# Will this change to a Trainium2 kernel pass its check?

The kernel runs 3 model parts in a row (fastc, vitl, phimoe) on the 8 cores of one Trainium2 chip. It is written with Tile and Bass and kept as a source tree under src/, which a build step joins into one file. The check builds it, runs it in the instruction-level simulator with the race detector on, and compares the outputs with a reference. The source before the change passes.

## The change

~~~diff
--- a/src/schedule.py
+++ b/src/schedule.py
@@ -69,10 +69,11 @@
     with opened(m, [h.last_got[:, :, :]], 1, "last") as cc:
         project(m, v, h, own)
         last_to_all(m, h, cc)
+    stream.start(17, behind=(h.last_got,))
     with opened(m, [h.shares[:, :, :]], 1) as cc:
         last_mlp(m, v, h, own)
         cc.send(shares_to_all(h))
-    stream.start(16, 17, 18, behind=(h.shares,))
+    stream.start(16, 18, behind=(h.shares,))
     return own
 def phimoe(m, v, h, own):
     y1, y2 = [(t[:, :, :], t[:, 0, :]) for t in v.y1_all], (h.y2_all[:, :, :], h.y2_all[:, 0, :])
~~~

## Review

The change moves stream.start of entry 17 ahead of the last_mlp step in src/schedule.py, with h.last_got in place of h.shares as its guard. Which lines over src/ name stream, last_got and shares?

~~~text
$ grep -rnE 'stream|last_got|shares' src
src/vitl/last.py:12:                last = nc.tensor.matmul(ps[j], lhsT=v.up[0][:, k, 128 * j : 128 * j + 128], rhs=h.last_got[:, k, :], start=k == 0, stop=k == 7)
src/vitl/last.py:16:        done.at(pe.now(), h.last_got, v.up[0])
src/vitl/project.py:60:    cc.from_core(m, 7, h.last_got[:, :, :], h.last_send[:, :, :])
src/vitl/state.py:5:from src.common.stream import Batch
src/vitl/state.py:9:    def __init__(self, m, stream):
src/vitl/state.py:37:        self.raw, self.folded = (stream.place(n, 6, b, k, width) for n, b, k, width in (("vl_raw", 0, 24, 128), ("vl_folded", 6144, 4, 384)))
src/vitl/state.py:39:        stream.load("vl_raw", 6, self.raw, [(self.raw[:, 8 * j + 4 * h : 8 * j + 4 * h + 4, :], i["vitl_w_" + k][512 * h : 512 * h + 512, :].rearrange("(p k) n -> p k n", k=4))
src/vitl/state.py:41:        self.wo = stream.add("vl_wo", 7, 0, i["vitl_w_o"])
src/vitl/state.py:43:        self.up = [stream.place(f"vl_up{j}", 8 + j, 0, 8, 1024) for j in range(4)]
src/vitl/state.py:44:        self.down = [stream.place(f"vl_down{j}", 12 + j, 0, 8, 1024) for j in range(3)] + [at("vl_down3", [128, 8, 1024], BF16)]
src/vitl/state.py:47:            stream.load(f"vl_up{j}", 8 + j, self.up[j], [(self.up[j][:, :, 128 * t : 128 * (t + n)], up[:, :, m.ds(u * 512, 128 * n)]) for t, u, n in parts])
src/vitl/state.py:48:            stream.load(f"vl_down{j}", 12 + j, self.down[j], [(self.down[j][:, t : t + n, :], down[:, m.ds(u * 4, n), :]) for t, u, n in parts])
src/schedule.py:3:from src.common.stream import Stream
src/schedule.py:15:from src.phimoe.rows import shares_to_all
src/schedule.py:25:def fastc(m, f, v, h, stream):
src/schedule.py:26:    start(m, f, stream)
src/schedule.py:35:    stream.start(3, 4, 5, 6, behind=(f.kT, f.V))
src/schedule.py:39:    stream.start(8, 9, behind=(f.mix_got,))
src/schedule.py:43:        stream.start(10, 11)
src/schedule.py:52:def vitl(m, f, v, h, stream, y0_all):
src/schedule.py:55:    stream.start(12, behind=v.c_all)
src/schedule.py:59:    stream.start(7, 13, 14)
src/schedule.py:67:    stream.start(15, behind=(v.mix_got,))
src/schedule.py:69:    with opened(m, [h.last_got[:, :, :]], 1, "last") as cc:
src/schedule.py:72:    with opened(m, [h.shares[:, :, :]], 1) as cc:
src/schedule.py:74:        cc.send(shares_to_all(h))
src/schedule.py:75:    stream.start(16, 17, 18, behind=(h.shares,))
src/schedule.py:97:    stream = Stream(m)
src/schedule.py:98:    f, v, h = Fastc(m, stream), Vitl(m, stream), Phimoe(m, stream)
src/schedule.py:101:        fastc(m, f, v, h, stream)
src/schedule.py:102:        phimoe(m, v, h, vitl(m, f, v, h, stream, y0_all))
src/common/memory.py:110:    "ph_last_got": (28672, "project", "mlp"),
src/common/memory.py:118:    "ph_shares": (22528, "mlp", "pattend"),
src/common/exchange.py:47:def opened(m, outs, sends, stream=None):
src/common/exchange.py:48:    with m.tc.collective(replica_groups=EVERYONE, shared_outs=outs, sems=sends, stream=stream) as cc:
src/phimoe/rows.py:4:def shares_to_all(h):
src/phimoe/rows.py:5:    return to_all(h.shares[:, :, :], h.share[:, :], "R p f -> S p R f")
src/phimoe/rows.py:11:        last = nc.tensor.matmul(y1, lhsT=m.const.ident[:, :], rhs=h.shares[:, r, :], start=r == 0, stop=r == 7)
src/phimoe/state.py:4:from src.common.stream import Batch
src/phimoe/state.py:7:    def __init__(self, m, stream):
(62 lines in all)
~~~

The grep listed the calls of stream.start in src/schedule.py and the placement of ph_last_got in src/common/memory.py. What order of steps does src/schedule.py set around lines 52 to 80?

~~~text
$ cat -n src/schedule.py | sed -n '1,80p'
1	from src.common.exchange import in_written_order, on_core_0, opened
2	from src.common.names import BF16, SP
3	from src.common.stream import Stream
4	from src.fastc import attend as fc_attend
5	from src.fastc.conv import conv
6	from src.fastc.config import EPS
7	from src.fastc.ffn import ffn, then_norm
8	from src.fastc.final import rows_plan, second_group, store_rows, then_out, to_next, turn_out
9	from src.fastc.qkv import queries_keys, to_heads, values, values_to_heads
10	from src.fastc.start import Meanwhile, load_small, other_diagonals, start
11	from src.fastc.state import Fastc
12	from src.phimoe import attend as ph_attend
13	from src.phimoe.leave import collect, leave, mix_to_all
14	from src.phimoe.prepare import prepare, turn_keys
15	from src.phimoe.rows import shares_to_all
16	from src.phimoe.state import Phimoe
17	from src.vitl import attend as vl_attend
18	from src.vitl.config import PIECES
19	from src.vitl.enter import enter
20	from src.vitl.fold import Fold, fold_bias_now
21	from src.vitl.last import last_mlp
22	from src.vitl.mlp import Own, rest
23	from src.vitl.project import last_to_all, project, turn_bias
24	from src.vitl.state import Vitl
25	def fastc(m, f, v, h, stream):
26	    start(m, f, stream)
27	    ffn(m, f, f.xin, "f1", f.f1up, f.f1down, Meanwhile(m, f), then_norm(m, f, EPS), 3)
28	    with opened(m, [f.qT[0:64, :], f.kT[0:64, :]], 2) as cc:
29	        queries_keys(m, f)
30	        cc.send(*to_heads(f))
31	    with opened(m, [f.V[:, :, 0:64]], 3, "values") as cc:
32	        values(m, f)
33	        cc.send(*values_to_heads(f))
34	    other_diagonals(m, f)
35	    stream.start(3, 4, 5, 6, behind=(f.kT, f.V))
36	    with opened(m, [f.mix_got[0:84, :, :]], 1) as cc:
37	        fc_attend.attend(m, f)
38	        cc.send(fc_attend.to_owners(f))
39	    stream.start(8, 9, behind=(f.mix_got,))
40	    load_small(m, f, v, h)
41	    with opened(m, [c[:, :, :, :] for c in v.c_all], 2) as cc:
42	        conv(m, f)
43	        stream.start(10, 11)
44	        ffn(m, f, f.x, "f2", f.f2up, f.f2down, Fold(m, v), then_out(m, f), 5)
45	        turn_out(m, f, 0)
46	        cc.send(to_next(f, v, 0))
47	        second_group(m, f)
48	        fold_bias_now(m, v)
49	        turn_keys(m, h, (0, 1))
50	        turn_out(m, f, 1)
51	        cc.send(to_next(f, v, 1))
52	def vitl(m, f, v, h, stream, y0_all):
53	    turn_bias(m, v)
54	    enter(m, v)
55	    stream.start(12, behind=v.c_all)
56	    plan, outs = rows_plan(f, v, y0_all)
57	    with opened(m, outs, 2, "aside") as cc:
58	        cc.point_to_point(m, plan, outs)
59	    stream.start(7, 13, 14)
60	    v.load_late(m, h)
61	    with opened(m, [v.mix_got[:, :, :]], 1) as cc:
62	        vl_attend.attend(m, v)
63	        cc.send(vl_attend.to_owners(v))
64	    store_rows(m, f, y0_all)
65	    prepare(m, h)
66	    turn_keys(m, h, (2, 3))
67	    stream.start(15, behind=(v.mix_got,))
68	    own = Own(m, v)
69	    with opened(m, [h.last_got[:, :, :]], 1, "last") as cc:
70	        project(m, v, h, own)
71	        last_to_all(m, h, cc)
72	    with opened(m, [h.shares[:, :, :]], 1) as cc:
73	        last_mlp(m, v, h, own)
74	        cc.send(shares_to_all(h))
75	    stream.start(16, 17, 18, behind=(h.shares,))
76	    return own
77	def phimoe(m, v, h, own):
78	    y1, y2 = [(t[:, :, :], t[:, 0, :]) for t in v.y1_all], (h.y2_all[:, :, :], h.y2_all[:, 0, :])
79	    with opened(m, [out for out, _ in y1[:2]], 2, "aside") as cc:
80	        ph_attend.attend(m, h, own)
~~~

The grep showed that Batch and Stream come from src/common/stream.py. How does start in that file use its guard argument, its ring places, its queue and its semaphores?

~~~text
$ cat -n src/common/stream.py | sed -n '1,80p'
1	from src.common.engines import section, whole
2	from src.common.memory import RING, RING_AT, SLOT
3	from src.common.names import BF16
4	def hold(m, tensors):
5	    if tensors:
6	        m.nc.sync.keepalive_nop([m.nc.sync.lower_ap(whole(t)) for t in tensors])
7	class Batch:
8	    def __init__(self, m, done, name):
9	        self.done, self.sem, self.count, self.tensors = done, m.tc.alloc_semaphore("in_" + name), 0, []
10	    def load(self, queue, tensor, *moves):
11	        for out, src in moves:
12	            queue.dma_start(out=out, in_=src).then_inc(self.sem, 16)
13	        self.count += 16 * len(moves)
14	        self.tensors.append(tensor)
15	    def end(self):
16	        self.done.more[(self.sem, self.count)] = self.tensors
17	class Stream:
18	    def __init__(self, m):
19	        self.m, self.loads, self.sems = m, {}, {}
20	    def add(self, name, slot, inner, src, group=None):
21	        t = self.place(name, slot, inner, src.shape[0] // 128, src.shape[1])
22	        self.load(name, slot, t, [(t[:, :, :], src.rearrange("(k p) n -> p k n", p=128))], group)
23	        return t
24	    def place(self, name, slot, inner, k, n):
25	        return self.m.arena.on(name, [128, k, n], BF16, RING_AT + (slot % RING) * SLOT + inner)
26	    def add_at(self, name, slot, offset, src, group=None):
27	        t = self.m.arena.on(name, [128, src.shape[0] // 128, src.shape[1]], BF16, offset)
28	        self.load(name, slot, t, [(t[:, :, :], src.rearrange("(k p) n -> p k n", p=128))], group)
29	        return t
30	    def load(self, name, slot, tensor, moves, group=None):
31	        self.loads.setdefault(slot, []).append((group or name, tensor, moves))
32	    def start(self, *slots, behind=()):
33	        with section(self.m, "load") as done:
34	            hold(self.m, behind)
35	            self.emit(done, *slots)
36	            next(iter(done.more.values())).extend(behind)
37	    def emit(self, done, *slots, first=None):
38	        for s in slots:
39	            groups = {}
40	            for group, tensor, moves in self.loads.pop(s):
41	                groups.setdefault(group, []).append((tensor, moves))
42	            for n, (group, loads) in enumerate(groups.items()):
43	                if first is not None and n >= first:
44	                    self.loads.setdefault(s, []).extend((group, *load) for load in loads)
45	                    continue
46	                sem, count = self.sem(s, group), 0
47	                for tensor, moves in loads:
48	                    for out, src in moves:
49	                        self.m.nc.sync.dma_start(out=out, in_=src).then_inc(sem, 16)
50	                        count += 16
51	                done.more[(sem, count)] = [tensor for tensor, _ in loads]
52	    def sem(self, slot, group):
53	        place, groups = slot % RING, self.sems.setdefault(slot % RING, {})
54	        names = groups.setdefault(slot, [])
55	        if group not in names:
56	            names.append(group)
57	        n = names.index(group)
58	        if (place, n) not in self.sems:
59	            self.sems[place, n] = self.m.tc.alloc_semaphore(f"in_{place}_{n}")
60	        return self.sems[place, n]
~~~

The grep showed ph_last_got at offset 28672 in src/common/memory.py. Which tiles have which offsets and lifetimes, and where does the streamed weight memory lie?

~~~text
$ cat -n src/common/memory.py | sed -n '1,80p'
1	STAGES = ("start", "ffn1", "heads", "attend", "conv", "ffn2", "out",
2	          "enter", "vattend", "keys", "project", "mlp",
3	          "pattend", "leave")
4	SLAB = 212_000
5	RING_AT, SLOT, RING = 61_440, 16_384, 8
6	FIXED_AT = RING_AT + RING * SLOT
7	PLAN = {
8	    "ident": (0, "start", "leave"),
9	    "minus": (256, "start", "keys"),
10	    "pick": (512, "start", "project"),
11	    "half": (1856, "start", "pattend"),
12	    "fc_early_rows": (2048, "start", "ffn1"),
13	    "fc_up_rows_f1": (6144, "start", "ffn1"),
14	    "fc_up_rows_f2": (7168, "start", "ffn1"),
15	    "fc_taps_rows": (3072, "start", "heads"),
16	    "fc_rows": (2432, "start", "heads"),
17	    "fc_bias_rows": (4096, "start", "ffn2"),
18	    "fc_angles": (9216, "start", "ffn1"),
19	    "fc_mix_got": (16000, "start", "conv"),
20	    "fc_n_stats": (18048, "start", "out"),
21	    "fc_n_mv": (18112, "start", "out"),
22	    "fc_n_rstd": (18144, "start", "out"),
23	    "fc_n_xn0": (18176, "start", "out"),
24	    "fc_n_xn1": (19200, "start", "out"),
25	    "fc_mask": (32704, "start", "conv"),
26	    "fc_xin0": (32768, "start", "ffn1"),
27	    "fc_xin1": (33792, "start", "ffn1"),
28	    "fc_rinv": (60896, "start", "attend"),
29	    "tops": (210976, "start", "vattend"),
30	    "fc_early_cols": (2304, "ffn1", "ffn1"),
31	    "fc_b_ups_f1": (2880, "ffn1", "ffn1"),
32	    "fc_b_ups_f2": (2944, "ffn1", "ffn2"),
33	    "fc_cols": (2688, "ffn1", "ffn2"),
34	    "fc_taps_cols": (3328, "ffn1", "heads"),
35	    "fc_trig": (8192, "ffn1", "ffn1"),
36	    "fc_x": (9856, "ffn1", "out"),
37	    "fc_hT": (20224, "ffn1", "ffn2"),
38	    "fc_diag": (21568, "ffn1", "conv"),
39	    "fc_trigT": (30784, "ffn1", "heads"),
40	    "fc_rot": (31424, "ffn1", "heads"),
41	    "fc_hid": (34816, "ffn1", "ffn1", "ffn2", "ffn2"),
42	    "fc_wqk": (40960, "ffn1", "heads"),
43	    "fc_qT": (53760, "ffn1", "attend"),
44	    "fc_kT": (56352, "ffn1", "attend"),
45	    "fc_V": (58912, "ffn1", "attend"),
46	    "fc_raw": (13952, "heads", "heads"),
47	    "fc_straight": (35328, "heads", "heads"),
48	    "fc_turned": (36608, "heads", "heads"),
49	    "fc_qk": (49152, "heads", "attend"),
50	    "fc_v0": (51712, "heads", "attend"),
51	    "fc_v1": (52736, "heads", "attend"),
52	    "fc_mix_send": (13952, "attend", "conv"),
53	    "fc_PT0": (32768, "attend", "attend"),
54	    "fc_PT1": (36224, "attend", "attend"),
55	    "fc_rest": (60256, "attend", "attend"),
56	    "fc_part": (60768, "attend", "attend"),
57	    "fc_bc_g_out": (6144, "conv", "out"),
58	    "fc_bc_b_out": (7168, "conv", "out"),
59	    "fc_gate": (32768, "conv", "conv"),
60	    "fc_u": (35456, "conv", "conv"),
61	    "vl_c_all0": (51200, "conv", "enter"),
62	    "vl_c_all1": (56320, "conv", "enter"),
63	    "vl_rows": (208896, "conv", "ffn2"),
64	    "vl_bv": (209984, "conv", "out"),
65	    "vl_gb16": (209408, "conv", "out"),
66	    "ph_rows": (210496, "conv", "keys"),
67	    "ph_flag": (209440, "conv", "mlp"),
68	    "vl_V": (13952, "ffn2", "vattend"),
69	    "vl_b_o": (25600, "ffn2", "project"),
70	    "fc_y00": (40960, "ffn2", "vattend"),
71	    "vl_qT": (43008, "ffn2", "vattend"),
72	    "vl_kT": (47104, "ffn2", "vattend"),
73	    "vl_cols": (209152, "ffn2", "project"),
74	    "vl_gain": (209920, "ffn2", "ffn2"),
75	    "vl_bv2": (210240, "ffn2", "enter"),
76	    "fc_cT0": (16064, "out", "enter"),
77	    "fc_cT1": (16704, "out", "enter"),
78	    "fc_y01": (41984, "out", "vattend"),
79	    "vl_bias": (209952, "out", "enter"),
80	    "vl_c": (2048, "enter", "enter"),
~~~

Those lines gave the order of steps, the place as slot modulo RING (8), and start holding the guard with a keepalive on nc.sync. In its method sem, entry 17 gets place 1, as does entry 9, vl_up1. Hazards so far: an overwrite of weights that are still read, wherever entry 17 lies, and semaphores of place 1 shared with entry 9. Where are entries 16, 17 and 18 declared, which tensors do they hold, and with what groups?

~~~text
$ cat -n src/phimoe/state.py | sed -n '1,75p'
1	from src.common.columns import Columns
2	from src.common.names import BF16, F32
3	from src.common.memory import FIXED_AT, RING_AT, SLOT
4	from src.common.stream import Batch
5	from src.phimoe.config import OWN, ROWS
6	class Phimoe:
7	    def __init__(self, m, stream):
8	        at, i = m.arena.at, m.ins
9	        self.cols = Columns(m, "ph", [], spare=2)
10	        self.gb_rows, self.gb = at("ph_gb_rows", [4, 1024], BF16), at("ph_gb", [128, 8, 4], F32)
11	        self.own_rows = at("ph_own_rows", [128, 32], BF16)
12	        self.ident32 = at("ident32", [128, 128], F32)
13	        self.mask = at("ph_mask", [64, OWN], F32)
14	        self.tiles16 = at("ph_tiles16", [OWN, 4, OWN], BF16)
15	        self.rot = at("ph_rot", [128, 128], BF16)
16	        self.keys, self.values = (m.arena.on("ph_" + n, [128, OWN, 2, 128], BF16, FIXED_AT + b) for n, b in (("keys", 0), ("values", 8192)))
17	        self.flag = at("ph_flag", [128, 1], F32)
18	        self.avg = at("ph_avg", [128, 128], BF16)
19	        self.last_send = at("ph_last_send", [128, 8, ROWS], BF16)
20	        self.last_got = at("ph_last_got", [128, 8, ROWS], BF16)
21	        self.last_hid = at("ph_last_hid", [128, 4, ROWS], BF16)
22	        self.last_x = at("ph_last_x", [128, 8 * ROWS], F32)
23	        self.share = at("ph_share", [128, 8 * ROWS], BF16)
24	        self.shares = at("ph_shares", [128, 8, 8 * ROWS], BF16)
25	        self.xT = at("ph_xT", [128, 8, OWN], BF16)
26	        self.c = at("ph_c", [128, 8, OWN], F32)
27	        self.sq = at("ph_sq", [128, 8, OWN], BF16)
28	        self.root = at("ph_root", [128, 2], F32)
29	        self.diag = at("ph_diag", [OWN, OWN], F32)
30	        self.ones = at("ph_ones", [OWN, 128], F32)
31	        self.cn = at("ph_cn", [128, 8, OWN], F32)
32	        self.y1T = at("ph_y1T", [128, 8, ROWS], BF16)
33	        self.scaled = at("ph_scaled", [128, 2, 8, OWN], F32)
34	        self.hT = at("ph_hT", [128, 2, 8, OWN], BF16)
35	        self.raw = at("ph_raw", [128, 5, OWN], BF16)
36	        self.qk = at("ph_qk", [128, 5, OWN], BF16)
37	        self.vT = at("ph_vT", [128, OWN], BF16)
38	        self.v_new = at("ph_v_new", [OWN, 128], BF16)
39	        self.sT = at("ph_sT", [128, 2, 64], F32)
40	        self.s_new = at("ph_s_new", [64, OWN], F32)
41	        self.P = at("ph_P", [64, 272], F32)
42	        self.Pn = at("ph_Pn", [64, 272], BF16)
43	        self.PT = at("ph_PT", [128, 2, 64], BF16)
44	        self.PT_new = at("ph_PT_new", [OWN, 64], BF16)
45	        self.stats = at("ph_stats", [64, 8], F32)
46	        self.mix = at("ph_mix", [128, 64], BF16)
47	        self.mix_all = at("ph_mix_all", [128, 8, 64], BF16)
48	        self.mixT = at("ph_mixT", [128, 16, ROWS], BF16)
49	        self.y2_all = at("ph_y2_all", [ROWS, 8, 256], BF16)
50	        self.wq, self.wk, self.wv = (self.weight(m, stream, k, s, b, i["phimoe_w_" + k]) for k, s, b in (("q", 16, 7 * SLOT), ("k", 17, 0), ("v", 17, 4096)))
51	        self.wo = stream.add_at("ph_wo", 18, RING_AT + 8192, i["phimoe_w_o"])
52	    @staticmethod
53	    def weight(m, stream, k, slot, inner, src):
54	        t = m.arena.on("ph_w" + k, [128, 16, src.shape[1]], BF16, RING_AT + inner)
55	        stream.load("ph_w" + k, slot, t, [(t[:, :, :].rearrange("p (c k) n -> p c (k n)", c=2), src.rearrange("(c p k) n -> p c (k n)", p=128, k=8))], "q" if k == "q" else "kv")
56	        return t
57	    def load_small(self, batch, m):
58	        q, i, r = m.nc.sync, m.ins, self.cols.n - 2
59	        table = m.nc.inline_tensor(m.np.array([[r == 7] for r in range(8)], dtype="float32"), name="ph_last_core")
60	        batch.load(q, self.flag, (self.flag[:, :], table[m.ds(m.pid, 1), :].to_broadcast([128, 1])))
61	        self.cols.load(batch, q, [(self.cols.rows[r + j : r + j + 1, c : c + 64], i[k]) for j, k in enumerate(("phimoe_cos", "phimoe_sin")) for c in (0, 64)])
62	    def load_late(self, batch, q, ins):
63	        batch.load(q, self.gb_rows, *[(self.gb_rows[2 * j : 2 * j + 2, :], ins["phimoe_" + k].rearrange("(c n) -> c n", c=2)) for j, k in enumerate(("g_a", "b_a"))])
64	    def load(self, m, done):
65	        for t, k in ((self.keys, "phimoe_k_past"), (self.values, "phimoe_v_past")):
66	            batch = Batch(m, done, k)
67	            batch.load(m.nc.sync, t, *[(t[:, b : b + 8, :, :], m.ins[k][b : b + 8, 0, :, :].rearrange("b (p t) e -> p b t e", p=128)) for b in range(0, OWN, 8)])
68	            batch.end()
~~~

The lines that place and load vl_up and vl_down were listed earlier: 43, 44, 47 and 48 of src/vitl/state.py. Which moves load entry 9?

~~~text
$ cat -n src/vitl/state.py | sed -n '1,75p'
1	from src.common.columns import Columns
2	from src.common.engines import section
3	from src.common.names import BF16, F32
4	from src.common.norms import Norm
5	from src.common.stream import Batch
6	from src.common.memory import RING_AT, SLOT
7	from src.vitl.config import PIECES
8	class Vitl:
9	    def __init__(self, m, stream):
10	        at, i = m.arena.at, m.ins
11	        keys = ["g_m", "b_m", "b_up", "b_q", "b_k"]
12	        self.cols = Columns(m, "vl", [(k, i["vitl_" + k]) for k in keys])
13	        self.gb16 = at("vl_gb16", [128, 2, 8], BF16)
14	        self.gain = at("vl_gain", [128, 8], F32)
15	        self.bias = at("vl_bias", [128, 2], F32)
16	        self.bv = at("vl_bv", [1, 128], BF16)
17	        self.bv2 = at("vl_bv2", [128, 128], BF16)
18	        self.rinv = at("vl_rinv", [128, 4], F32)
19	        self.c_all = [at(f"vl_c_all{j}", [128, 8, 4, 80], BF16) for j in range(2)]
20	        self.c = at("vl_c", [128, 4, 1024], BF16)
21	        self.qT = at("vl_qT", [128, 2, 1024], BF16)
22	        self.kT = at("vl_kT", [128, 2, 1024], BF16)
23	        self.V = at("vl_V", [128, 8, 2, 66], BF16)
24	        self.PT = [at(f"vl_PT{j}", [128, 8, 256], BF16) for j in range(2)]
25	        self.mix_send = at("vl_mix_send", [128, 8, 2, 64], BF16)
26	        self.mix_got = at("vl_mix_got", [128, 8, 128], BF16)
27	        self.mixT = at("vl_mixT", [128, 8, 128], BF16)
28	        self.xr = at("vl_xr", [128, 512], BF16)
29	        self.b_o = at("vl_b_o", [128, 1024], BF16)
30	        self.b_down = at("vl_b_down", [128, 1024], BF16)
31	        self.xb = at("vl_xb", [128, 1024], F32)
32	        self.norm = Norm(m, "vl_n", 128, 1, 1024)
33	        self.shift = at("vl_shift", [128, 1], F32)
34	        self.hT = at("vl_hT", [128, 8, 128], BF16)
35	        self.hid = [at(f"vl_hid{j}", [128, 8, 128], BF16) for j in range(4)]
36	        self.y1_all = [m.arena.on(f"vl_y1_all{i}", [128, 8, width], BF16, RING_AT + 2 * SLOT + 16 * first) for i, (first, width, _) in enumerate(PIECES)]
37	        self.raw, self.folded = (stream.place(n, 6, b, k, width) for n, b, k, width in (("vl_raw", 0, 24, 128), ("vl_folded", 6144, 4, 384)))
38	        self.low = m.arena.on("vl_low", [128, 384], F32, RING_AT + 6 * SLOT + 9216)
39	        stream.load("vl_raw", 6, self.raw, [(self.raw[:, 8 * j + 4 * h : 8 * j + 4 * h + 4, :], i["vitl_w_" + k][512 * h : 512 * h + 512, :].rearrange("(p k) n -> p k n", k=4))
40	                                            for j, k in enumerate("qkv") for h in range(2)])
41	        self.wo = stream.add("vl_wo", 7, 0, i["vitl_w_o"])
42	        up, down = (i["vitl_w_" + k].rearrange("(k p) n -> p k n", p=128) for k in ("up", "down"))
43	        self.up = [stream.place(f"vl_up{j}", 8 + j, 0, 8, 1024) for j in range(4)]
44	        self.down = [stream.place(f"vl_down{j}", 12 + j, 0, 8, 1024) for j in range(3)] + [at("vl_down3", [128, 8, 1024], BF16)]
45	        for j in range(4):
46	            parts = [(0, m.pid, 4), (4, (m.pid & 6) + ((m.pid + 1) & 1), 4)] if j == 0 else [(0, ((m.pid & 6) + 2 * j) & 6, 8)]
47	            stream.load(f"vl_up{j}", 8 + j, self.up[j], [(self.up[j][:, :, 128 * t : 128 * (t + n)], up[:, :, m.ds(u * 512, 128 * n)]) for t, u, n in parts])
48	            stream.load(f"vl_down{j}", 12 + j, self.down[j], [(self.down[j][:, t : t + n, :], down[:, m.ds(u * 4, n), :]) for t, u, n in parts])
49	        self.up2 = at("vl_up2", [128, 2, 32], F32)
50	        self.b_up = at("vl_b_up", [128, 32], F32)
51	    def load(self, batch, q, ins):
52	        self.cols.load(batch, q)
53	        rows = lambda k, h: ins[f"vitl_{k}_a"][512 * h : 512 * h + 512].rearrange("(p k) -> p k", k=4)
54	        batch.load(q, self.gb16, *[(self.gb16[:, j, 4 * h : 4 * h + 4], rows(k, h)) for j, k in enumerate("gb") for h in range(2)])
55	        batch.load(q, self.bv, (self.bv[:, :], ins["vitl_b_v"].unsqueeze(0)))
56	    def load_late(self, m, h):
57	        q, i = m.nc.sync, m.ins
58	        with section(m, "vl_load_late") as done:
59	            batch = Batch(m, done, "late")
60	            batch.load(q, self.b_o, (self.b_o[0:1, :], i["vitl_b_o"].unsqueeze(0)))
61	            batch.load(q, self.b_down, (self.b_down[:, :], i["vitl_b_down"].unsqueeze(0).to_broadcast([128, 1024])))
62	            h.load_late(batch, q, i)
63	            batch.end()
~~~

src/vitl/last.py line 12 reads v.up[0] in the new window. Which ring tensors does last_mlp read or write, on which engines, and what does it wait for?

~~~text
$ cat -n src/vitl/last.py | sed -n '1,60p'
1	from src.common.engines import section
2	from src.common.names import ACT, ALU
3	from src.phimoe.config import LAST, ROWS
4	from src.vitl.config import SLOPE
5	def last_mlp(m, v, h, own):
6	    nc, pe, act, dve, rows = m.nc, m.pe, m.act, m.dve, slice(LAST, LAST + ROWS)
7	    with section(m, "vl_last") as done:
8	        own.begin(done)
9	        ps = [m.arena.bank(6)[:, ROWS * j : ROWS * j + ROWS] for j in range(4)]
10	        for j in range(4):
11	            for k in range(8):
12	                last = nc.tensor.matmul(ps[j], lhsT=v.up[0][:, k, 128 * j : 128 * j + 128], rhs=h.last_got[:, k, :], start=k == 0, stop=k == 7)
13	        act.wait(pe.did(last))
14	        for j in range(4):
15	            hid = act.did(nc.scalar.activation(out=h.last_hid[:, j, :], in_=ps[j], func=ACT.Silu, scale=SLOPE, bias=v.b_up[:, j : j + 1]))
16	        done.at(pe.now(), h.last_got, v.up[0])
17	        x = m.arena.bank(7)[:, 0:256]
18	        for k in range(8):
19	            last = nc.tensor.transpose(x[:, ROWS * k : ROWS * k + ROWS], v.xb[rows, k:1024:8], h.ident32[rows, rows])
20	        dve.wait(pe.did(last))
21	        kept = dve.did(nc.vector.tensor_scalar(h.last_x[:, :], x, h.flag[:, 0:1], None, ALU.mult))
22	        own.up(1)
23	        share, ended = m.arena.bank(6)[:, 128:384], []
24	        def second():
25	            pe.wait(hid)
26	            for k in range(8):
27	                for j in range(4):
28	                    last = nc.tensor.matmul(share[:, ROWS * k : ROWS * k + ROWS], lhsT=v.down[0][:, j, k:1024:8], rhs=h.last_hid[:, j, :], start=j == 0, stop=j == 3)
29	                    if k < 7 or j < 3:
30	                        yield
31	            ended.append(pe.did(last))
32	        own.up(4, between=second())
33	        dve.wait(*ended, kept)
34	        made = dve.did(nc.vector.scalar_tensor_tensor(h.share[:, :], share, 1 / SLOPE, h.last_x[:, :], ALU.mult, ALU.add))
35	        done.at(ended[0], v.xb, h.ident32, v.down[0], h.last_hid, m.arena.pairs[3])
36	        done.at(hid, h.last_hid, v.b_up, m.arena.pairs[3])
37	        done.at(made, h.last_x, h.flag, h.share, m.arena.pairs[3])
38	        own.up(11)
39	        own.down(28)
40	        own.end()
~~~

src/phimoe/state.py lines 50 and 54 put entry 17 (ph_wk, ph_wv) at RING_AT and RING_AT+4096, so over vl_up0 in place 0, while last_mlp reads v.up[0] after the new start. Hazards: a write ahead of those readers, shared semaphores. src/common/stream.py imports section from src/common/engines.py. How does section hand its done points to Tile, and what does Line wait on?

~~~text
$ cat -n src/common/engines.py | sed -n '1,60p'
1	from contextlib import contextmanager
2	class Line:
3	    def __init__(self, sem, engine):
4	        self.engine, self.sem, self.n, self.seen = engine, sem, 0, {}
5	    def did(self, ins):
6	        ins.then_inc(self.sem, 1)
7	        self.n += 1
8	        return self, self.n
9	    def wait(self, *ticks):
10	        for tick in ticks:
11	            if tick is None:
12	                continue
13	            line, n = tick
14	            if self.seen.get(line, 0) < n:
15	                self.engine.wait_ge(line.sem, n)
16	                self.seen[line] = n
17	    def now(self):
18	        return self, self.n
19	class Done:
20	    def __init__(self):
21	        self.pe, self.act, self.dve, self.pool, self.more = [], [], [], [], {}
22	    def at(self, tick, *tensors):
23	        line, n = tick
24	        self.more.setdefault((line.sem, n), []).extend(tensors)
25	@contextmanager
26	def section(m, name):
27	    lines = {"pe": m.pe, "act": m.act, "dve": m.dve, "pool": m.pool}
28	    for line in lines.values():
29	        line.n, line.seen = 0, {}
30	    done, table = Done(), {}
31	    with m.tc.tile_critical(name=name, done=table):
32	        yield done
33	        for key, line in lines.items():
34	            tensors = getattr(done, key)
35	            assert line.n > 0 or not tensors, (name, key)
36	            if line.n:
37	                table.setdefault((line.sem, line.n), []).extend(whole(t) for t in tensors)
38	        for key, tensors in done.more.items():
39	            table.setdefault(key, []).extend(whole(t) for t in tensors)
40	def whole(t):
41	    return t[(slice(None),) * len(t.shape)]
42	class Banks:
43	    def __init__(self, m, banks):
44	        self.m, self.banks, self.turn, self.free = m, banks, 0, {}
45	    def take(self):
46	        b = self.banks[self.turn % len(self.banks)]
47	        self.turn += 1
48	        self.m.pe.wait(self.free.get(b))
49	        return b
50	    def give(self, b, tick):
51	        self.free[b] = tick
~~~

src/common/engines.py shows that section wraps tc.tile_critical and that a table of (semaphore, count) to tensors says when each tensor is done. Which pages in docs/ describe tile_critical, done tables and keepalive?

~~~text
$ grep -rnE 'tile_critical|critical|keepalive|overlap' docs
(library or docs, not printed)
~~~

The grep in docs/ pointed to programming-models/02-tile.md lines 118 to 155 for the rules of a critical with a done table. What does an entry wait for, by engine, and how do aliases of one address count?

~~~text
$ cat -n docs/trainium-docs/programming-models/02-tile.md | sed -n '114,180p'
(library or docs, not printed)
~~~

By 02-tile.md, in a section with done= Tile makes a load or matmul of the body follow conflicting work from ahead of the section on the tensors it uses. For such sections the page counts two tensors as aliases if alloc_sbuf_tensor_at gave them bytes in common and each has its own name argument (a tensor with an SBTensorHandle built by the kernel is none); Tile then orders their accesses like overlapping accesses to a single tensor, at the edges of a body and in code that is in no body. If vl_up0 and the new weights are placed so, last_mlp would wait for the new loads, which come first. src/vitl/last.py shows calls own.begin, own.up, own.down and own.end. Which reads of v.up[0] and v.down[0] do these make?

~~~text
$ cat -n src/vitl/mlp.py | sed -n '1,80p'
1	from src.common.engines import Banks, section
2	from src.common.names import ACT, ALU
3	from src.common.norms import in_turn
4	from src.vitl.config import PIECES, SLOPE
5	class Own:
6	    def __init__(self, m, v):
7	        self.m, self.v, self.t, self.piece, self.k = m, v, 0, 0, 0
8	    def begin(self, done, banks=(0, 1, 2, 3)):
9	        self.done, self.banks, self.made, self.used = done, Banks(self.m, banks), {}, {}
10	    def end(self):
11	        for tick, tensor in self.used.values():
12	            self.done.at(tick, tensor)
13	    def use(self, tick, *tensors):
14	        for t in tensors:
15	            self.used[tick[0], id(t)] = tick, t
16	    def up(self, n, hT={}, between=iter(())):
17	        m, v, nc = self.m, self.v, self.m.nc
18	        for t in range(self.t, self.t + n):
19	            b, w = self.banks.take(), v.up[t // 8]
20	            ps = m.arena.bank(b)[:, 0:128]
21	            for i, k in enumerate(in_turn(8)):
22	                m.pe.wait(hT.get(k))
23	                next(between, None)
24	                last = nc.tensor.matmul(ps, lhsT=w[:, k, t % 8 * 128 : t % 8 * 128 + 128], rhs=v.hT[:, k, :], start=i == 0, stop=i == 7)
25	            ready = m.pe.did(last)
26	            m.act.wait(ready)
27	            self.made[t] = m.act.did(nc.scalar.activation(out=v.hid[t // 8][:, t % 8, :], in_=ps, func=ACT.Silu, scale=SLOPE, bias=v.b_up[:, t : t + 1]))
28	            self.banks.give(b, self.made[t])
29	            self.use(ready, w, v.hT, m.arena.pairs[b // 2])
30	            self.use(self.made[t], v.hid[t // 8], v.b_up, m.arena.pairs[b // 2])
31	        self.t += n
32	    def down(self, n):
33	        m, v, nc = self.m, self.v, self.m.nc
34	        for i in range(n):
35	            (first, width, b), k = PIECES[self.piece], self.k
36	            ps, pair = m.arena.bank(b)[:, 0:width], m.arena.pairs[b // 2]
37	            m.pe.wait(self.made.get(k), None if k else self.banks.free.get(b))
38	            last = nc.tensor.matmul(ps, lhsT=v.hid[k // 8][:, k % 8, :], rhs=v.down[k // 8][:, k % 8, first : first + width], start=k == 0, stop=k == 31)
39	            self.k = (k + 1) % 32
40	            if k % 8 == 7 or i == n - 1:
41	                ready = m.pe.did(last)
42	                self.use(ready, v.hid[k // 8], v.down[k // 8], pair)
43	            if k == 31:
44	                m.dve.wait(ready)
45	                y1 = v.y1_all[self.piece]
46	                made = m.dve.did(nc.vector.scalar_tensor_tensor(y1[:, 0, :], ps, 1 / SLOPE, v.xb[:, first : first + width], ALU.mult, ALU.add))
47	                self.use(made, y1, v.xb, pair)
48	                self.piece += 1
49	def rest(m, v, own, n):
50	    with section(m, "vl_rest") as done:
51	        own.begin(done)
52	        own.down(n)
53	        own.end()
~~~

src/vitl/project.py line 60 sends to h.last_got from core 7. Which own.up calls and which reads of v.up[0] stand in project before the new start?

~~~text
$ cat -n src/vitl/project.py | sed -n '1,65p'
1	from src.common.consts import add_row
2	from src.common.engines import section
3	from src.common.names import ALU
4	from src.common.norms import Turner, in_turn
5	from src.common.warm import keep_warm
6	from src.phimoe.config import LAST, ROWS
7	from src.vitl.config import EPS, SLOPE
8	def turn_bias(m, v):
9	    nc, dve, b = m.nc, m.dve, v.cols.at["b_up"]
10	    with section(m, "vl_bias") as done:
11	        both = v.cols.cols[:, b : b + 32].unsqueeze(1).to_broadcast([128, 2, 32])
12	        dve.wait(dve.did(nc.vector.tensor_scalar(v.up2[:, :, :], both, SLOPE, None, ALU.mult)))
13	        pid, twice = m.pid_dve, v.up2[:, :, :].rearrange("p a t -> p (a t)")
14	        for t, u, n in ((0, pid, 4), (4, (pid & 6) + ((pid + 1) & 1), 4), (8, (pid & 6) + 2, 24)):
15	            dve.did(nc.vector.tensor_copy(out=v.b_up[:, t : t + n], in_=twice[:, m.ds(u * 4, n)]))
16	        done.dve = [v.cols.cols, v.up2, v.b_up]
17	def add_mix(m, v, turner):
18	    nc, pe = m.nc, m.pe
19	    x = [(m.arena.bank(b)[:, 0:n], slice(c, c + n)) for b, c, n in ((4, 0, 512), (5, 512, 256), (2, 768, 256))]
20	    for ps, cols in x:
21	        add_row(m, ps, v.b_o[:, cols], 0, 128)
22	        y0 = slice(cols.start % 512, (cols.stop - 1) % 512 + 1)
23	        nc.tensor.matmul(ps, lhsT=m.const.ident[:, :], rhs=v.xr[:, y0], start=False, stop=False)
24	    turner.flip(lambda k: v.mix_got[:, k, :], 8)
25	    mixT = turner.plain(v.mixT[:, :, :], 8)
26	    for c, (ps, cols) in enumerate(x):
27	        for n, k in enumerate(in_turn(8)):
28	            pe.wait(mixT[k])
29	            last = nc.tensor.matmul(ps, lhsT=v.mixT[:, k, :], rhs=v.wo[:, k, cols], start=False, stop=n == 7)
30	        v.norm.part(m, 0, c, ps, pe.did(last))
31	    return x
32	def project(m, v, h, own):
33	    nc, pe, act, dve, s = m.nc, m.pe, m.act, m.dve, v.norm
34	    with section(m, "vl_project") as done:
35	        turner = Turner(m, done, v.mixT, 128)
36	        x = add_mix(m, v, turner)
37	        done.at(pe.now(), v.mix_got, v.b_o, v.xr, v.mixT, v.wo, *m.arena.pairs[1:3])
38	        ready = s.by_both(m, x, EPS, v.shift)
39	        keep_warm(m, 9)
40	        turner.home = v.hT
41	        turner.flip(lambda k: s.xn[0][:, 128 * k : 128 * k + 128], 8, ready)
42	        done.at(pe.now(), s.xn[0])
43	        done.at(act.now(), s.xn[0], v.shift, *s.own(), m.arena.pairs[2])
44	        ticks = turner.scaled(v.hT, 8, lambda k: v.cols("g_m", k), lambda k: v.cols("b_m", k))
45	        done.at(ticks[3], v.cols.cols)
46	        done.at(ticks[7], v.cols.cols)
47	        keep_warm(m, 2)
48	        dve.wait(ticks[3], ticks[7])
49	        sent = dve.did(nc.vector.tensor_copy(out=h.last_send[:, :, :], in_=v.hT[:, :, LAST : LAST + ROWS]))
50	        done.at(sent, h.last_send)
51	        for ps, cols in x:
52	            dve.did(nc.vector.tensor_tensor(v.xb[:, cols], ps, v.b_down[:, cols], ALU.add))
53	        own.begin(done, (0, 1, 3))
54	        own.up(12, dict(enumerate(ticks)))
55	        own.end()
56	        done.pe = [m.const.ident, m.const.pick]
57	        done.dve = [v.xb, v.b_down, v.shift, *s.own(), *s.xn, *m.arena.pairs[1:3]]
58	        done.pool = [s.rstd, s.mv, m.const.half]
59	def last_to_all(m, h, cc):
60	    cc.from_core(m, 7, h.last_got[:, :, :], h.last_send[:, :, :])
~~~

src/vitl/project.py line 54 runs own.up(12), so up[0] is read before the start, and src/vitl/last.py line 12 reads it after. Tile would order loads first, then this read of replaced bytes. What is printed shows ph_wk and ph_wv landing on vl_up0 ahead of a read of v.up[0]. How a read of replaced bytes is judged was not shown; that point stays open.

## Verdict

1. The change issues entry 17 (ph_wk, ph_wv) before last_mlp, guarded by h.last_got instead of h.shares.
2. src/phimoe/state.py lines 50 and 54 place both at RING_AT and RING_AT+4096, whatever their entry number. src/vitl/state.py line 43 places vl_up0 there too (8 % 8 = 0), with 8*1024*2 = 16384 bytes.
3. Before, the loads were written after last_mlp, whose line 12 reads v.up[0][:, k, ...] for k 0 to 7. Line 16 of src/vitl/last.py lists v.up[0] as done, so Tile held the loads behind that read.
4. Now the loads come first in traced order. If they are aliases in the sense of 02-tile.md, Tile orders them at the edges of these sections in that order: the loads wait for the readers in project (line 54, own.up(12)), and the matmuls in last_mlp wait for the loads. So a data race is unlikely.
5. Semaphore: in_1_0 is shared by entries 9 and 17, but by 02-tile.md, where a semaphore is listed in done=, an increment that this core makes in the body is held until the count of the section before is complete; closed.
6. The main risk fires: line 12 reads vl_up0 after its k 0 to 3 became key and value weights. Whether the simulator tracks the owner of bytes was not shown; a bad read is likely, plain wrong values the alternative.

Forecast: bad read.

## The check

~~~text
tile_stack_fastc_vitl_phimoe.py: 39 modules, 2009 lines
E   concourse.bass_interp.WorkerFailure: Worker process crashed during simulation: 8 (exit code 1)
E   Worker 8 raised RuntimeError: Attempt to read data for sbuf tensor timed_kernel/vl_up0_211 (id: 120) accessed memory that's potentially conflicting with
E     - timed_kernel/ph_wk_266 (debug: Some(OpDebugInfo(OpDebugInfoData { op_name: None, tensorizer_id: None, filename: Some("tile_stack_fastc_vitl_phimoe.py"), lineno: Some(182), bass_funcname: Some("common_arena__Arena.on"), kernel_name: Some("test_tile_stack_fastc_vitl_phimoe:timed_kernel"), 
E    [len(self.mem_ids) = 177]
E   caused by RuntimeError: in instruction I-4326: OpDebugInfo(OpDebugInfoData { op_name: None, tensorizer_id: None, filename: Some("tile_stack_fastc_vitl_phimoe.py"), lineno: Some(1419), bass_funcname: Some("vitl_last__last_mlp"), kernel_name: Some("test_tile_stack_fastc_vitl_phimoe:timed_kernel"), 
1 failed
~~~

## Finding the cause

The check reported it as a bad read: last_mlp, reading vl_up0 on worker 8, met bytes last written through ph_wk. That settles the point left open. Does the kernel pass when entry 17 starts right behind last_mlp, still ahead of the send of shares and still behind h.last_got?

The message names a read of vl_up0 in last_mlp that meets ph_wk. src/phimoe/state.py lines 50 and 54 place ph_wk and ph_wv at RING_AT and RING_AT+4096, inside vl_up0 (place 0 by src/vitl/state.py line 43), although they are loaded as entry 17. src/vitl/last.py line 12 multiplies with v.up[0] for k 0 to 7, and line 16 lists it as done after that. The change put stream.start(17) before last_mlp, so Tile saw the loads as coming between project's use of vl_up0 and this read, and the read found the new weights. Written behind last_mlp, the loads wait for the count of line 16, not for the arrival of h.shares.

~~~diff
--- a/src/schedule.py
+++ b/src/schedule.py
@@ -69,9 +69,9 @@
     with opened(m, [h.last_got[:, :, :]], 1, "last") as cc:
         project(m, v, h, own)
         last_to_all(m, h, cc)
-    stream.start(17, behind=(h.last_got,))
     with opened(m, [h.shares[:, :, :]], 1) as cc:
         last_mlp(m, v, h, own)
+        stream.start(17, behind=(h.last_got,))
         cc.send(shares_to_all(h))
     stream.start(16, 18, behind=(h.shares,))
     return own
~~~

The kernel likely passes: line 12 of src/vitl/last.py reads vl_up0 before ph_wk and ph_wv are written, the loads still start without waiting for h.shares, and entries 16 and 18 keep their old guard.

~~~text
tile_stack_fastc_vitl_phimoe.py: 39 modules, 2009 lines
Relative error of output 0 in the simulator: 3.701e-03
Relative error of output 1 in the simulator: 4.550e-03
Relative error of output 2 in the simulator: 5.669e-03
1 passed
~~~

The fix was run again with one part left out at a time (lines of the changed kernel):
- src/schedule.py:72: needed; without it: E   KeyError: 17
- src/schedule.py:75: needed; without it: E   concourse.bass_interp.WorkerFailure: Worker process crashed during simulation: 1 (exit code 1), 2 (exit code 1), 3 (exit code 1), 4 (exit code 1), 5 (exit code 1), 6 (exit code 1), 7 (exit code 1)

## Why

Entry 17 loads ph_wk and ph_wv, which src/phimoe/state.py lines 50 and 54 place at RING_AT and RING_AT+4096. src/vitl/state.py line 43 puts vl_up0, of 16384 bytes per partition, at RING_AT as well, so both loads begin inside it. The change wrote stream.start(17) ahead of last_mlp, whose line 12 in src/vitl/last.py still multiplies with v.up[0]. On worker 8 that read of vl_up0 found bytes last written through ph_wk, and the run stopped. The fix moved only this start behind last_mlp, with the same guard h.last_got, and passed; the place of the start is the only difference between the two runs.

In these runs, the read of vl_up0 failed when the load of entry 17 over its bytes was written ahead of it, and held when the load was written behind it.

Read before the verdict: src/schedule.py:1-80, src/common/stream.py:1-80, src/common/memory.py:1-80, src/phimoe/state.py:1-75, src/vitl/state.py:1-75, src/vitl/last.py:1-60, src/common/engines.py:1-60, docs/trainium-docs/programming-models/02-tile.md:114-180, src/vitl/mlp.py:1-80, src/vitl/project.py:1-65.
